# Will this change to a Trainium2 kernel pass its check?

The kernel runs 3 model parts in a row (dcn, ernie, nllbd) on the 8 cores of one Trainium2 chip. It is written with Tile and Bass and kept as a source tree under src/, which a build step joins into one file. The check builds it, runs it in the instruction-level simulator with the race detector on, and compares the outputs with a reference. The source before the change passes.

## The change

~~~diff
--- a/src/common/fibers.py
+++ b/src/common/fibers.py
@@ -1,11 +1,21 @@
-def weave(pattern, **fibers):
-    for letter in pattern.replace(" ", ""):
-        if letter.isupper():
-            run(fibers[letter.lower()])
-        else:
-            next(fibers[letter], None)
-    for fiber in fibers.values():
-        run(fiber)
+class Weave:
+    def __init__(self, **fibers):
+        self.fibers, self.done = fibers, set()
+    def add(self, **fibers):
+        assert not self.fibers.keys() & fibers.keys()
+        self.fibers.update(fibers)
+    def play(self, pattern):
+        for letter in pattern.replace(" ", ""):
+            name = letter.lower()
+            assert name not in self.done, f"fiber {name} is over"
+            if letter.isupper():
+                run(self.fibers[name])
+                self.done.add(name)
+            elif next(self.fibers[name], self) is self:
+                self.done.add(name)
+    def finish(self):
+        for name in self.fibers.keys() - self.done:
+            assert next(self.fibers[name], self) is self, f"fiber {name} has steps left"
 def run(*fibers):
     for fiber in fibers:
         for _ in fiber:
--- a/src/dcn/deep.py
+++ b/src/dcn/deep.py
@@ -23,10 +23,14 @@
         ex.scatter(k.arena[f"dcn.part_all{half}"][:], part[:])
 def reduce(k, half):
     parts, h, bias = k.arena[f"dcn.part_all{half}"], k.arena["dcn.h2T"], k.vec.column("dcn_b_d2")
-    total = k.tmp([P, 512], F32, "half32")
-    for n in (4, 2):
-        k.nc.vector.tensor_add(parts[:, :n, :], parts[:, :n, :], parts[:, n : 2 * n, :])
-    k.nc.vector.tensor_add(total[:], parts[:, 0, :], parts[:, 1, :])
+    if half == 0:
+        total = k.tmp([P, 512], F32, "half32")
+        for n in (4, 2):
+            k.nc.vector.tensor_add(parts[:, :n, :], parts[:, :n, :], parts[:, n : 2 * n, :])
+        k.nc.vector.tensor_add(total[:], parts[:, 0, :], parts[:, 1, :])
+    else:
+        total = k.arena.bank("acc", [P, 512], F32)
+        accumulate(k, total[:], [(k.arena["ident"][:], parts[:, r, :]) for r in range(8)])
     for m in range(4):
         c = 4 * half + m
         k.nc.scalar.activation(h[:, c, :], total[:, P * m : P * (m + 1)], ACT.Relu, bias=bias[:, c : c + 1])
--- a/src/dcn/out.py
+++ b/src/dcn/out.py
@@ -11,15 +11,13 @@
 def output(k, stats):
     nc, y, x3, gain = k.nc, k.arena["dcn.y"], k.arena["dcn.x3"], k.arena["dcn.gain"]
     mean, rstd = moments(k, stats, P, EPS)
+    ss, junk = k.tmp([P, 2], F32, "sums"), k.tmp([P, 512], BF16, "half16")
     acc = project(k, k.arena["dcn.h2T"], k.weight("dcn.w_d3"), P, 8, ["dcn_b_d3", "dcn_b_n"])
-    ss, junk = k.tmp([P, 2], F32, "sums"), k.tmp([P, 512], BF16, "half16")
     normed = [k.tmp([P, 512], F32, "half32") for _ in HALVES]
     for xn, at in zip(normed, HALVES):
-        nc.vector.tensor_scalar(out=xn[:], in0=x3[:, at], scalar1=mean, scalar2=rstd, op0=ALU.subtract, op1=ALU.mult)
-    for xn, at, engine in zip(normed, HALVES, (nc.gpsimd, nc.vector)):
-        engine.tensor_mul(xn[:], xn[:], gain[:, at])
+        nc.vector.scalar_tensor_tensor(out=xn[:], in0=x3[:, at], scalar=mean, in1=gain[:, at], op0=ALU.subtract, op1=ALU.mult)
     for n, (xn, a, at) in enumerate(zip(normed, acc, HALVES)):
-        nc.vector.tensor_add(y[:, at], a[:], xn[:])
+        nc.vector.scalar_tensor_tensor(out=y[:, at], in0=xn[:], scalar=rstd, in1=a[:], op0=ALU.mult, op1=ALU.add)
         nc.scalar.activation(junk[:], y[:, at], ACT.Square, accum_out=ss[:, n : n + 1])
     nc.vector.tensor_add(ss[:, :1], ss[:, :1], ss[:, 1:])
     return ss
--- a/src/schedule.py
+++ b/src/schedule.py
@@ -1,6 +1,6 @@
 from src.common import consts
 from src.common.exchange import opened
-from src.common.fibers import run, weave
+from src.common.fibers import Weave, run
 from src.common.shapes import BF16
 from src.dcn import cross, deep, hand
 from src.dcn import out as dcn_out
@@ -58,34 +58,49 @@
         run(qkv.block(k, 0))
         at("ernie.attn0")
         k.late.load(k.nc.sync)
-        weave("amqaqmamqaqmaqma", a=attention.block(k, 0), q=qkv.block(k, 1), m=memory.keys_values(k))
-        run(attn_out.block(k, ex, 0))
+        w = Weave(
+            m=memory.keys_values(k),
+            a=attention.block(k, 0),
+            o=attn_out.block(k, ex, 0),
+            x=mid.block(k, ex, 0),
+            f=ffn.block(k, ex, 0),
+            p=ernie_out.block(k, ex, 0),
+        )
+        _second_block(k, ex, w)
+        _third_block(k, ex, w)
+        w.add(n=nllbd.layer(k, ex, at))
+        w.play("ama mam aqaqa oooO")
         at("ernie.attn1")
-        weave("aqaqaqaq xx aqaa", a=attention.block(k, 1), q=qkv.block(k, 2), x=mid.block(k, ex, 0))
+        w.play("qqQ bmbM b xb X bB ttT")
         hand.gather(k, ex, 0)
-        run(attn_out.block(k, ex, 1))
+        w.play("fff r")
+        at("ernie.ffn0")
+        w.play("fffF rrrR yY")
+        k.late.turn()
+        w.play("pP")
         hand.gather(k, ex, 2)
-        k.late.turn()
-        f0 = ffn.block(k, ex, 0)
-        next(f0)
-        at("ernie.ffn0")
-        weave("fafaffafafaa", f=f0, a=attention.block(k, 2))
-        at("ernie.mid1")
-        run(mid.block(k, ex, 1), attn_out.block(k, ex, 2))
         at("ernie.out0")
-        run(ernie_out.block(k, ex, 0))
+        w.play("cc n gc n c n g n c n C n gg uu n uU gG n z n Z n vvv n s n S n vv n v V n h n H nnN")
         hand.gather(k, ex, 3)
-        _tail(k, ex, at)
-def _tail(k, ex, at):
-    fibers = dict(
-        n=nllbd.layer(k, ex, at),
-        f=ffn.block(k, ex, 1),
-        m=mid.block(k, ex, 2),
-        o=ernie_out.block(k, ex, 1),
-        g=ffn.block(k, ex, 2),
-        p=ernie_out.block(k, ex, 2),
+        w.finish()
+def _second_block(k, ex, w):
+    w.add(
+        q=qkv.block(k, 1),
+        b=attention.block(k, 1),
+        t=attn_out.block(k, ex, 1),
+        y=mid.block(k, ex, 1),
+        g=ffn.block(k, ex, 1),
+        s=ernie_out.block(k, ex, 1),
     )
-    weave("ff nf nf nf nf nF nm nM n o ng nO ng ng ng ng nG n p nP", **fibers)
+def _third_block(k, ex, w):
+    w.add(
+        r=qkv.block(k, 2),
+        c=attention.block(k, 2),
+        u=attn_out.block(k, ex, 2),
+        z=mid.block(k, ex, 2),
+        v=ffn.block(k, ex, 2),
+        h=ernie_out.block(k, ex, 2),
+    )
 def run_all(k):
     at = lambda stage: k.stream.advance(stage)
     with k.tc.manual_schedule():
~~~

## Review

The diff rewrites the order in src/schedule.py: the weave function becomes a Weave class, the fibers of the three ernie blocks interleave differently, and k.late.turn moves. What does the current schedule do at each stage before and after run(qkv.block(k, 0))?

~~~text
$ cat -n src/schedule.py | sed -n '1,80p'
1	from src.common import consts
2	from src.common.exchange import opened
3	from src.common.fibers import run, weave
4	from src.common.shapes import BF16
5	from src.dcn import cross, deep, hand
6	from src.dcn import out as dcn_out
7	from src.dcn import x as dcn_x
8	from src.ernie import attention, attn_out, ffn, mid, qkv, rope
9	from src.ernie import out as ernie_out
10	from src.ernie.config import BLOCKS
11	from src.nllbd import flow as nllbd
12	from src.nllbd import memory
13	ORDER = [
14	    ("start", "dcn.x"), ("dcn.deep1",), ("dcn.deep2",), ("dcn.cross1",), ("dcn.out",), ("dcn.hand",), ("nllbd.memory",), ("ernie.attn0",),
15	    ("ernie.attn1", "ernie.mid0"), ("ernie.attn2", "ernie.ffn0", "ernie.mid1"),
16	    ("ernie.out0", "ernie.ffn1", "ernie.mid2", "ernie.out1", "ernie.ffn2", "ernie.out2", "nllbd.self", "nllbd.self_out",
17	     "nllbd.cross", "nllbd.cross_out", "nllbd.ffn", "nllbd.out"),
18	]
19	def _start(k):
20	    k.nc.scalar.preload_act_table_set("natural_log_exp_and_others")
21	    k.stream.advance("start")
22	    k.vec.load(k.nc.scalar)
23	    rope.load(k)
24	    k.stream.advance("dcn.x")
25	    consts.build(k)
26	    dcn_x.load(k)
27	def _dcn(k, at):
28	    received = [k.arena[f"dcn.{n}"][:] for n in ("z_all", "part_all0", "part_all1")]
29	    with opened(k, len(received), received) as ex:
30	        for n in range(2):
31	            dcn_x.turn(k, n)
32	            if n == 0:
33	                k.vec.turn()
34	            cross.first(k, ex, n)
35	            deep.first(k, n)
36	        dcn_x.turn_own(k)
37	        deep.second(k, ex)
38	        rope.tables(k)
39	        cross.begin(k)
40	        dcn_out.gain(k)
41	        run(cross.second(k))
42	        at("dcn.cross1")
43	        for half in range(2):
44	            deep.reduce(k, half)
45	        return dcn_out.output(k, cross.third(k))
46	def _received(k):
47	    names = ["nllbd.x"] + [f"nllbd.{n}_all" for n in ("mix", "o", "cmix", "co", "part", "sum")]
48	    names += [f"ernie.{n}_all{b}" for n in ("in", "o", "h", "d") for b in range(BLOCKS)]
49	    return [k.arena[n][:] for n in names] + [t[:, :] for t in (*k.y0_all, *k.y1_all)]
50	def _layers(k, at, ss):
51	    k.y0_all = [k.nc.dram_tensor(f"y0_all{j}", [256, 1024], BF16) for j in range(hand.PIECES)]
52	    k.y1_all = [k.nc.dram_tensor(f"y1_all{b}", [256, 1024], BF16) for b in range(BLOCKS)]
53	    at("dcn.hand")
54	    with opened(k, len(_received(k)), _received(k)) as ex:
55	        hand.send(k, ex, ss)
56	        hand.gather(k, ex, 1)
57	        at("nllbd.memory")
58	        run(qkv.block(k, 0))
59	        at("ernie.attn0")
60	        k.late.load(k.nc.sync)
61	        weave("amqaqmamqaqmaqma", a=attention.block(k, 0), q=qkv.block(k, 1), m=memory.keys_values(k))
62	        run(attn_out.block(k, ex, 0))
63	        at("ernie.attn1")
64	        weave("aqaqaqaq xx aqaa", a=attention.block(k, 1), q=qkv.block(k, 2), x=mid.block(k, ex, 0))
65	        hand.gather(k, ex, 0)
66	        run(attn_out.block(k, ex, 1))
67	        hand.gather(k, ex, 2)
68	        k.late.turn()
69	        f0 = ffn.block(k, ex, 0)
70	        next(f0)
71	        at("ernie.ffn0")
72	        weave("fafaffafafaa", f=f0, a=attention.block(k, 2))
73	        at("ernie.mid1")
74	        run(mid.block(k, ex, 1), attn_out.block(k, ex, 2))
75	        at("ernie.out0")
76	        run(ernie_out.block(k, ex, 0))
77	        hand.gather(k, ex, 3)
78	        _tail(k, ex, at)
79	def _tail(k, ex, at):
80	    fibers = dict(
~~~

The printed schedule shows the old stage marks ernie.mid1 and ernie.attn1 and four gathers, and the diff drops the mark ernie.mid1. The diff's new fiber letters and k.arena.bank calls raise the question: where are banks and yields used in src/ernie?

~~~text
$ grep -rnE 'bank\(|yield|def (tmp|accumulate|project|block|layer|keys_values|advance|turn|gather)|ORDER|tile_pool' src
src/main.py:12:from src.schedule import ORDER, run_all
src/main.py:20:    last = ORDER[-1][-1]
src/main.py:28:        k = Kernel(tc, ins, outs, Arena(sbuf, psum, bufs, ORDER), work)
src/ernie/rope.py:12:def turn(k, out, raw, ps, b):
src/ernie/mid.py:5:def block(k, ex, b):
src/ernie/mid.py:9:    acc = k.arena.bank("aux", [P, 8, 32], F32)
src/ernie/mid.py:18:    yield
src/ernie/mid.py:19:    ss = k.arena.bank("aux", [P, 32], F32)
src/ernie/attention.py:8:    s = k.arena.bank("wide", [P, 1024], F32) if n > 512 else k.arena.bank("score", [P, 512], F32)
src/ernie/attention.py:19:        ps = k.arena.bank("tp", [P, n, P], F32)
src/ernie/attention.py:23:def block(k, b):
src/ernie/attention.py:34:    def turn(l, heads):
src/ernie/attention.py:38:        acc = k.arena.bank("aux", [P, HEADS, P], F32)
src/ernie/attention.py:42:    yield
src/ernie/attention.py:44:    yield
src/ernie/attention.py:46:    yield
src/ernie/attention.py:48:    yield
src/ernie/attention.py:50:    yield
src/ernie/ffn.py:15:def block(k, ex, b):
src/ernie/ffn.py:20:        acc = k.arena.bank("dense", [P, 2, 8, 32], F32)
src/ernie/ffn.py:26:    yield
src/ernie/ffn.py:30:    yield
src/ernie/ffn.py:34:    yield
src/ernie/ffn.py:37:        acc = k.arena.bank("dense", [P, 2, 8, 32], F32)
src/ernie/ffn.py:43:            yield
src/ernie/attn_out.py:4:def block(k, ex, b):
src/ernie/attn_out.py:8:        acc = k.arena.bank("dense", [P, 2, 256], F32)
src/ernie/attn_out.py:15:            yield
src/ernie/qkv.py:6:def block(k, b):
src/ernie/qkv.py:14:        acc = k.arena.bank("dense", [P, 2, 2, 8, 16], F32)
src/ernie/qkv.py:19:        yield
src/ernie/qkv.py:21:        ps = k.arena.bank("dense", [P, n, 256], F32)
src/ernie/qkv.py:24:        yield
src/ernie/qkv.py:25:    ps = k.arena.bank("tp", [P, 2, P], BF16)
src/ernie/out.py:3:def block(k, ex, b):
src/ernie/out.py:5:    acc = k.arena.bank("aux", [P, 256], F32)
src/ernie/out.py:11:    yield
src/ernie/out.py:12:    ps = k.arena.bank("tp", [32, 8, P], BF16)
src/nllbd/cross_attn.py:7:    yield from norm.turned(k, hT, k.arena["nllbd.x1"], "c")
src/nllbd/cross_attn.py:8:    yield
(102 lines in all)
~~~

The listing shows banks dense, aux, tp, wide and score shared by the fibers; it was cut at 40 lines, so definitions outside src/ernie are not yet shown. attention.block yields five times in sight. From that grep: what do the attention fiber's steps open, in which banks and tmp slots?

~~~text
$ cat -n src/ernie/attention.py | sed -n '1,60p'
1	from src.common.evac import copy
2	from src.common.matmul import accumulate
3	from src.common.shapes import BF16, F32, P
4	from src.common.softmax import exponentials, scaled_identity
5	from src.ernie.config import HEADS, SCALE
6	def _scores(k, q, l, tile):
7	    n, kT = P * (tile + 1), k.arena["ernie.kT"]
8	    s = k.arena.bank("wide", [P, 1024], F32) if n > 512 else k.arena.bank("score", [P, 512], F32)
9	    for lo in range(0, n, 512):
10	        hi = min(n, lo + 512)
11	        k.nc.tensor.matmul(s[:, lo:hi], q[:, P * l : P * (l + 1)], kT[:, lo:hi], start=True, stop=hi < n)
12	        if hi == n:
13	            k.nc.tensor.matmul(s[:, n - P : n], k.arena["ident"][:], k.arena["mask"][:], start=False, stop=True)
14	    return s[:, :n]
15	def _turned(k, out, probs, total, tile, head):
16	    diag = scaled_identity(k, total, P)
17	    for r0 in range(0, tile + 1, 4):
18	        n = min(4, tile + 1 - r0)
19	        ps = k.arena.bank("tp", [P, n, P], F32)
20	        for r in range(n):
21	            accumulate(k, ps[:, r, :], [(probs[:, P * (r0 + r) : P * (r0 + r + 1)], diag[:])])
22	        copy(k, out[:, r0 : r0 + n, head, :], ps[:])
23	def block(k, b):
24	    q, v = k.q[b], k.arena["ernie.v"]
25	    mixT = k.mixed[b] = k.tmp([P, HEADS, 256], BF16, "mixed")
26	    turned = [k.tmp([P, 6, HEADS, P], BF16, "probsT") for _ in range(2)]
27	    def start(l):
28	        out = []
29	        for head in range(HEADS):
30	            s = _scores(k, q[:, head, :], l, 2 * b + l)
31	            probs = k.tmp([P, 768], BF16, "probs")
32	            out.append((probs, exponentials(k, probs[:, : s.shape[1]], s, P, SCALE)))
33	        return out
34	    def turn(l, heads):
35	        for head, (probs, total) in enumerate(heads):
36	            _turned(k, turned[l], probs, total, 2 * b + l, head)
37	    def mix(l):
38	        acc = k.arena.bank("aux", [P, HEADS, P], F32)
39	        accumulate(k, acc[:], [(v[:, r, :], turned[l][:, r]) for r in range(2 * b + l + 1)])
40	        copy(k, mixT[:, :, P * l : P * (l + 1)], acc[:])
41	    first = start(0)
42	    yield
43	    turn(0, first)
44	    yield
45	    second = start(1)
46	    yield
47	    mix(0)
48	    yield
49	    turn(1, second)
50	    yield
51	    mix(1)
~~~

The diff calls k.arena.bank("acc", ...) in deep.reduce, with the bank's size and rotation unknown. Where is bank defined, and where are Arena, tmp and the acc bank set and used?

~~~text
$ grep -rnE '"acc"|class |def (bank|tmp|accumulate|advance|__getitem__)|bufs=|pool\(|_stage|mm_queue' src
src/main.py:24:        tc.sbuf_pool(name="arena", bufs=1) as sbuf,
src/main.py:25:        tc.sbuf_pool(name="work", bufs=2) as work,
src/main.py:26:        tc.psum_pool(name="banks", bufs=1) as psum,
src/dcn/cross.py:8:    acc = k.arena.bank("acc", [P, 4, P], F32)
src/dcn/deep.py:9:        acc = k.arena.bank("acc", [P, 4, P], F32)
src/dcn/deep.py:19:                acc = k.arena.bank("acc", [P, 4, P], F32)
src/dcn/out.py:8:        acc = k.arena.bank("acc", [P, 512], F32)
src/common/arena.py:6:    "acc": (0, 1, 2, 3),
src/common/arena.py:15:class Buf:
src/common/arena.py:57:class Arena:
src/common/arena.py:63:    def __getitem__(self, name):
src/common/arena.py:68:    def bank(self, ring, shape, dtype):
src/common/stream.py:6:class Load:
src/common/stream.py:18:class Weight:
src/common/stream.py:22:    def __getitem__(self, at):
src/common/stream.py:25:class Stream:
src/common/stream.py:31:    def advance(self, stage):
src/common/vectors.py:4:class Vectors:
src/common/matmul.py:2:def accumulate(k, out, pairs):
src/common/exchange.py:5:class Exchange:
src/common/kernel.py:2:class Kernel:
src/common/kernel.py:9:    def tmp(self, shape, dtype, tag):
src/common/kernel.py:11:        return self.work.tile(list(shape), dtype, tag=tag, name=f"{tag}_{self.count}", bufs=1 if tag in SINGLE else 2)
src/build.py:43:class Module:
src/build.py:112:            self.edit(n.lineno, line.index(n.name.encode(), line.index(b"class " if isinstance(n, ast.ClassDef) else b"def ", n.col_offset) + 4), n.name, self.prefix + n.name)
~~~

attention.block allocates mixed and two probsT tiles at its first step; tmp gives one slot for tags in SINGLE and two otherwise. The acc ring holds banks 0 to 3. From the line of Arena.bank: which banks does each ring hold, and how does a ring rotate?

~~~text
$ cat -n src/common/arena.py | sed -n '1,80p'
1	from dataclasses import dataclass
2	from src.common.shapes import BANK, BF16, nbytes
3	ARENA_BYTES = 155 * 1024
4	RESTS = (4, 3, 2, 1, 0)
5	RINGS = {
6	    "acc": (0, 1, 2, 3),
7	    "rows": (4, 5, 0, 1),
8	    "score": (0, 1, 2, 3),
9	    "wide": (0, 2),
10	    "dense": (4, 5),
11	    "tp": (6, 7),
12	    "aux": (6, 7),
13	}
14	@dataclass(frozen=True)
15	class Buf:
16	    name: str
17	    shape: tuple
18	    first: str
19	    last: str
20	    dtype: object = BF16
21	    @property
22	    def size(self):
23	        return -(-nbytes(self.shape, self.dtype) // 32) * 32
24	def _slack(placed, lo, hi, first, last):
25	    slack = 99
26	    for o, size, f, l in placed:
27	        if o < hi and lo < o + size:
28	            gap = max(first - l, f - last)
29	            if gap <= 0:
30	                return None
31	            slack = min(slack, gap)
32	    return slack
33	def _place(bufs, at, limit, rest):
34	    placed, out = [], {}
35	    for b in bufs:
36	        first, last = at[b.first], at[b.last]
37	        assert first <= last, b
38	        spots = []
39	        for o in sorted({0} | {o + size for o, size, _, _ in placed}):
40	            slack = _slack(placed, o, o + b.size, first, last)
41	            if slack is not None:
42	                spots.append((o + b.size > limit, -min(slack, rest), o))
43	        out[b.name] = min(spots)[2]
44	        placed.append((out[b.name], b.size, first, last))
45	    return out, max(bufs, key=lambda b: out[b.name] + b.size)
46	def solve(bufs, order, limit=ARENA_BYTES, rounds=60):
47	    at = {s: i for i, stages in enumerate(order) for s in stages}
48	    for rest in RESTS:
49	        todo = sorted(bufs, key=lambda b: (-b.size, at[b.first], b.name))
50	        for _ in range(rounds):
51	            out, top = _place(todo, at, limit, rest)
52	            if out[top.name] + top.size <= limit:
53	                return out
54	            todo.remove(top)
55	            todo.insert(0, top)
56	    raise AssertionError(f"the arena is too small: {top.name} ends at {out[top.name] + top.size}")
57	class Arena:
58	    def __init__(self, sbuf, psum, bufs, order):
59	        self.sbuf, self.psum = sbuf, psum
60	        self.bufs = {b.name: b for b in bufs}
61	        self.offsets = solve(bufs, order)
62	        self.tiles, self.turn = {}, {}
63	    def __getitem__(self, name):
64	        if name not in self.tiles:
65	            b = self.bufs[name]
66	            self.tiles[name] = self.sbuf.tile(list(b.shape), b.dtype, offset=self.offsets[name], name=name.replace(".", "_"))
67	        return self.tiles[name]
68	    def bank(self, ring, shape, dtype):
69	        i = self.turn[ring] = self.turn.get(ring, -1) + 1
70	        starts = RINGS[ring]
71	        return self.psum.tile(list(shape), dtype, offset=starts[i % len(starts)] * BANK, name=f"{ring}{i}")
~~~

arena.py shows rings overlapping: tp and aux both take banks 6 and 7, acc and score share 0 to 3, rows adds 4, 5, 0, 1; arena offsets follow ORDER. Hazard one: bank sharing across yields. Hazard two: k.tmp slots held across yields by interleaved fibers. Who in src/nllbd requests which tag?

~~~text
$ grep -rnE 'k\.tmp\(|SINGLE|self\.work|bank\(' src/nllbd
src/nllbd/cross_attn.py:6:    hT = k.tmp([P, 8, ROWS], BF16, "turned")
src/nllbd/norm.py:7:    xn = k.tmp([ROWS, 1024], BF16, "row16")
src/nllbd/norm.py:22:    acc = k.arena.bank("aux", [P, ROWS], F32)
src/nllbd/memory.py:11:    acc = k.arena.bank("dense", [P, MEMORY], F32)
src/nllbd/memory.py:15:    acc = k.arena.bank("dense", [P, 3, P], F32)
src/nllbd/self_attn.py:9:    hT = k.tmp([P, 8, ROWS], BF16, "turned")
src/nllbd/self_attn.py:13:    acc = k.arena.bank("aux", [P, ROWS], F32)
src/nllbd/self_attn.py:15:    kT = k.tmp([P, ROWS], BF16, "keys")
src/nllbd/self_attn.py:17:    acc = k.arena.bank("aux", [ROWS, P], F32)
src/nllbd/self_attn.py:20:    v = k.tmp([ROWS, P], BF16, "values")
src/nllbd/ffn.py:9:    hT = k.tmp([P, 8, ROWS], BF16, "turned")
src/nllbd/ffn.py:12:    hid = k.tmp([P, 4, ROWS], BF16, "hidden")
src/nllbd/ffn.py:14:        acc = k.arena.bank("aux", [P, 2, ROWS], F32)
src/nllbd/ffn.py:22:        acc = k.arena.bank("rows", [ROWS, 512], F32)
src/nllbd/attn_out.py:6:    acc = k.arena.bank("aux", [ROWS, P], F32)
src/nllbd/attend.py:9:    probsT = k.tmp([tile, tiles, HEADS, ROWS], BF16, "probsT")
src/nllbd/attend.py:12:        s = k.arena.bank("score", [ROWS, n], F32)
src/nllbd/attend.py:17:        probs = k.tmp([ROWS, n], BF16, "probs")
src/nllbd/attend.py:22:        ps = k.arena.bank("tp", [tile, tiles, ROWS], F32)
src/nllbd/attend.py:28:        acc = k.arena.bank("aux", [P, ROWS], F32)
src/nllbd/out.py:6:    acc = k.arena.bank("aux", [ROWS, P], F32)
~~~

From the grep hit at src/common/kernel.py line 11, tmp chooses its slot count by SINGLE. Which tags are in SINGLE?

~~~text
$ cat -n src/common/kernel.py | sed -n '1,40p'
1	SINGLE = ("stats", "moments", "keys", "values", "yT", "gate512", "exp512", "silu512", "gate256", "exp256", "silu256", "hidden0", "hidden1", "hidden2")
2	class Kernel:
3	    def __init__(self, tc, ins, outs, arena, work):
4	        self.tc, self.nc, self.ins, self.outs = tc, tc.nc, ins, outs
5	        self.arena, self.work = arena, work
6	        self.count, self.marks, self.q, self.mixed = 0, {}, {}, {}
7	    def weight(self, name):
8	        return self.stream.weight(name)
9	    def tmp(self, shape, dtype, tag):
10	        self.count += 1
11	        return self.work.tile(list(shape), dtype, tag=tag, name=f"{tag}_{self.count}", bufs=1 if tag in SINGLE else 2)
~~~

The lines read show probs and probsT are outside SINGLE, so each has two slots, and nllbd/attend.py asks for both tags at lines 9 and 17 while attention.block holds them across yields. The diff puts n steps between c steps. Which nllbd function bodies and yields decide the n step where attend runs?

~~~text
$ grep -rnE 'yield|^def |^    for |    at\(|attend|^    k\.|_out\.|^HEADS|attn\.' src/nllbd
src/nllbd/cross_attn.py:3:from src.nllbd.attend import attend
src/nllbd/cross_attn.py:5:def mix(k, ex):
src/nllbd/cross_attn.py:7:    yield from norm.turned(k, hT, k.arena["nllbd.x1"], "c")
src/nllbd/cross_attn.py:8:    yield
src/nllbd/cross_attn.py:10:    yield
src/nllbd/cross_attn.py:12:    yield from attend(k, k.arena["nllbd.cmix"], k.arena["nllbd.kcT"][:], [vc[:, r, :] for r in range(3)], P, causal=False)
src/nllbd/norm.py:5:def turned(k, hT, x, which):
src/nllbd/norm.py:9:    yield
src/nllbd/norm.py:11:    for half in range(2):
src/nllbd/norm.py:20:def queries(k, hT, weight, bias):
src/nllbd/norm.py:26:    k.nc.vector.scalar_tensor_tensor(out=k.arena["nllbd.q"][:], in0=both, scalar=b, in1=heads, op0=ALU.add, op1=ALU.mult)
src/nllbd/config.py:3:HEADS = 2
src/nllbd/flow.py:2:def layer(k, ex, at):
src/nllbd/flow.py:3:    at("nllbd.self")
src/nllbd/flow.py:4:    yield from self_attn.mix(k, ex)
src/nllbd/flow.py:5:    yield
src/nllbd/flow.py:6:    at("nllbd.self_out")
src/nllbd/flow.py:7:    yield from attn_out.add(k, ex, "o", "nllbd.mix_all", "nllbd.x", "nllbd.x1")
src/nllbd/flow.py:8:    at("nllbd.cross")
src/nllbd/flow.py:9:    yield from cross_attn.mix(k, ex)
src/nllbd/flow.py:10:    yield
src/nllbd/flow.py:11:    at("nllbd.cross_out")
src/nllbd/flow.py:12:    yield from attn_out.add(k, ex, "co", "nllbd.cmix_all", "nllbd.x1", "nllbd.x2")
src/nllbd/flow.py:13:    at("nllbd.ffn")
src/nllbd/flow.py:14:    yield from ffn.partial(k, ex)
src/nllbd/flow.py:15:    yield
src/nllbd/flow.py:16:    at("nllbd.out")
src/nllbd/flow.py:17:    yield from out.output(k, ex)
src/nllbd/memory.py:5:def keys_values(k):
src/nllbd/memory.py:7:    for b in range(3):
src/nllbd/memory.py:10:        yield
src/nllbd/memory.py:13:    k.nc.scalar.activation(k.arena["nllbd.kcT"][:], acc[:], ACT.Identity, bias=k.vec.column("nllbd_b_ck"))
src/nllbd/memory.py:14:    yield
src/nllbd/memory.py:16:    for b in range(3):
src/nllbd/self_attn.py:5:from src.nllbd.attend import attend
src/nllbd/self_attn.py:7:def mix(k, ex):
src/nllbd/self_attn.py:10:    yield from norm.turned(k, hT, k.arena["nllbd.x"][:ROWS, :], "a")
src/nllbd/self_attn.py:11:    yield
src/nllbd/self_attn.py:22:    yield
src/nllbd/self_attn.py:23:    yield from attend(k, k.arena["nllbd.mix"], kT[:], [v[:]], ROWS, causal=True)
(58 lines in all)
~~~

The yields show self_attn.mix reaching attend in n step 4 (norm.py 9, self_attn.py 11 and 22 end steps 1 to 3), and the diff's order puts step 4 between c steps 4 and 5, while two probs tiles await turn(1). Does attend, from self_attn.py line 23, request probs in its first step?

~~~text
$ cat -n src/nllbd/attend.py | sed -n '1,45p'
1	from src.common.evac import copy
2	from src.common.matmul import accumulate
3	from src.common.shapes import BF16, F32, P
4	from src.common.softmax import exponentials, scaled_identity
5	from src.nllbd.config import HEADS, ROWS, SCALE
6	def attend(k, out, kT, values, tile, causal):
7	    q, n = k.arena["nllbd.q"], kT.shape[1]
8	    tiles = len(values)
9	    probsT = k.tmp([tile, tiles, HEADS, ROWS], BF16, "probsT")
10	    heads = []
11	    for h in range(HEADS):
12	        s = k.arena.bank("score", [ROWS, n], F32)
13	        terms = [(q[:, h, :], kT)]
14	        if causal:
15	            terms.append((k.arena["ident"][:, :ROWS], k.arena["mask"][:, :ROWS]))
16	        accumulate(k, s[:], terms)
17	        probs = k.tmp([ROWS, n], BF16, "probs")
18	        heads.append((probs, exponentials(k, probs[:], s[:], ROWS, SCALE)))
19	    yield
20	    for h, (probs, total) in enumerate(heads):
21	        diag = scaled_identity(k, total, ROWS)
22	        ps = k.arena.bank("tp", [tile, tiles, ROWS], F32)
23	        for r in range(tiles):
24	            accumulate(k, ps[:, r, :], [(probs[:, tile * r : tile * (r + 1)], diag[:])])
25	        copy(k, probsT[:, :, h, :], ps[:])
26	    yield
27	    for h in range(HEADS):
28	        acc = k.arena.bank("aux", [P, ROWS], F32)
29	        accumulate(k, acc[:], [(values[r], probsT[:, r, h, :]) for r in range(tiles)])
30	        at = slice(64 * h, 64 * (h + 1))
31	        copy(k, out[at, :], acc[at, :])
~~~

It does: attend.py 9 and 17 request one probsT and two probs before the first yield, so n step 4 asks for probs while turn(1) is still to come. Another open hazard is the diff's assertion that a fiber is over. How many yields do the ernie fibers have, loops included?

~~~text
$ grep -rnE '^ +(yield|for .*:$|if .*:$)' src
src/ernie/rope.py:4:    for i, name in enumerate(("ernie_cos", "ernie_sin")):
src/ernie/rope.py:7:    for i, name in enumerate(("ernie.cos", "ernie.sin")):
src/ernie/mid.py:18:    yield
src/ernie/attention.py:9:    for lo in range(0, n, 512):
src/ernie/attention.py:12:        if hi == n:
src/ernie/attention.py:17:    for r0 in range(0, tile + 1, 4):
src/ernie/attention.py:20:        for r in range(n):
src/ernie/attention.py:29:        for head in range(HEADS):
src/ernie/attention.py:35:        for head, (probs, total) in enumerate(heads):
src/ernie/attention.py:42:    yield
src/ernie/attention.py:44:    yield
src/ernie/attention.py:46:    yield
src/ernie/attention.py:48:    yield
src/ernie/attention.py:50:    yield
src/ernie/ffn.py:21:        for i, (w, j) in enumerate(parts):
src/ernie/ffn.py:26:    yield
src/ernie/ffn.py:30:    yield
src/ernie/ffn.py:34:    yield
src/ernie/ffn.py:36:    for m in range(0, 8, 2):
src/ernie/ffn.py:38:        for j in range(2):
src/ernie/ffn.py:42:        if m < 6:
src/ernie/ffn.py:43:            yield
src/ernie/attn_out.py:7:    for m in range(0, 8, 2):
src/ernie/attn_out.py:9:        for j in range(2):
src/ernie/attn_out.py:12:        for j in range(2):
src/ernie/attn_out.py:14:        if m < 6:
src/ernie/attn_out.py:15:            yield
src/ernie/qkv.py:13:    for lo in (0, 2):
src/ernie/qkv.py:15:        for i in range(2):
src/ernie/qkv.py:19:        yield
src/ernie/qkv.py:20:    for lo, n, out in ((0, 2, q[:]), (2, 1, kT[:, 256 * b : 256 * (b + 1)].unsqueeze(1))):
src/ernie/qkv.py:24:        yield
src/ernie/qkv.py:26:    for l in range(2):
src/ernie/out.py:8:    for odd in range(2):
src/ernie/out.py:11:    yield
src/ernie/out.py:13:    for c in range(8):
src/ernie/out.py:16:    if b == 0:
src/ernie/out.py:23:    for odd in range(2):
src/ernie/out.py:24:        for l in range(2):
src/nllbd/cross_attn.py:7:    yield from norm.turned(k, hT, k.arena["nllbd.x1"], "c")
(185 lines in all)
~~~

The loops grep covers the lengths of the ernie fibers; it was cut before most of src/nllbd. attend.py line 4 imports exponentials and scaled_identity from softmax. Which engines run exponentials and scaled_identity?

~~~text
$ cat -n src/common/softmax.py | sed -n '1,40p'
1	from src.common.shapes import ACT, ALU, AXIS_X, BF16, F32, P
2	def exponentials(k, out, scores, rows, scale):
3	    nc = k.nc
4	    shift, total = k.tmp([rows, 1], F32, "shift"), k.tmp([rows, 1], F32, "total")
5	    nc.vector.reduce_max(out=shift[:], in_=scores, axis=AXIS_X)
6	    nc.vector.tensor_scalar(out=shift[:], in0=shift[:], scalar1=-scale, scalar2=None, op0=ALU.mult)
7	    nc.scalar.activation(out, scores, ACT.Exp, bias=shift[:], scale=scale, accum_out=total[:])
8	    return total
9	def scaled_identity(k, total, rows):
10	    inverse, diag = k.tmp([rows, 1], F32, "inverse"), k.tmp([rows, rows], BF16, "diag")
11	    k.nc.vector.reciprocal(inverse[:], total[:])
12	    k.nc.vector.tensor_scalar(out=diag[:], in0=k.arena["ident"][:rows, :rows], scalar1=inverse[:], scalar2=None, op0=ALU.mult)
13	    return diag
~~~

The ernie yield counts in ffn.py, attn_out.py, qkv.py and out.py fit the diff's patterns; the nllbd counts past line 40 were cut, so they stay open. attend's exp runs on nc.scalar. What do the Tile pages say happens when a third tile of a two-slot tag is requested before the first tile's last use?

~~~text
$ grep -rnE '[Dd]eadlock|waits? (for|until|on).*(slot|release|tile)|(slot|buffer)s?.*(releas|reus|rotat)' docs
(library or docs, not printed)
~~~

The docs search showed, in 02-tile.md line 206, that inside a manual_schedule region, on the engines it orders, a written order in which an instruction needs a pool slot freed only by a later instruction of its own engine stops the compile. Still open: the engine of evac.copy, the total of nllbd yields and the arena lifetimes. Does the changed kernel deadlock on the probs slots?

## Verdict

1. The change interleaves attention.block(k, 2), letter c, with nllbd.layer, letter n. Before, weave finished that attention fiber before _tail started n.
2. kernel.py 1-11 gives the tags probs and probsT two slots each, since neither is in SINGLE. attention.py 29-33 takes two probs tiles in start(1), c step 3, and turn(1), c step 5, reads them at line 21.
3. self_attn.mix yields at norm.py 9 and self_attn.py 11 and 22, so attend starts in n step 4. The new order is c c n g c n c n g n c: n step 4 stands between c steps 4 and 5. attend.py 17 then requests two more probs tiles while both slots await turn(1).
4. probsT is less critical: mix(0), c step 4, has already read the first tile, whose slot attend.py 9 takes.
5. The Exp of softmax.py 7 on nc.scalar must wait for the matmuls of turn(1). For tile 5, attention.py 17-22 needs two tp banks per head, and RINGS gives tp two. The second head's matmuls need the first head's copies. A copy on nc.scalar stands behind the waiting second Exp, which closes a cycle. evac.copy was not read, so its engine is likely, not shown.
6. The ernie yields fit the patterns. Still open: the nllbd yield total against the new assertion, the arena lifetimes without the ernie.mid1 mark, the acc banks in deep.reduce, and the dcn/out.py arithmetic. The probs slots weigh most: deadlock.

Forecast: deadlock.

## The check

~~~text
tile_stack_dcn_ernie_nllbd.py: 45 modules, 1207 lines
E   concourse.bass_interp.DeadlockException: Deadlock detected!
E   Tile probs_141_1736 (needed by I-1741, InstActivation from src/common/softmax.py:7) is waiting for a slot of tag 'probs' of pool 'work' (bufs=2); all of that tag's slots are held by probs_129_1631, probs_138_1727.
E   Tile tp42_1766 (needed by I-1767, InstMatmult from src/common/matmul.py:5) is waiting for a slot of tag 'offset=12288 bytes=2048 bufs=1 align_bytes=32' of pool 'banks' (bufs=1); all of that tag's slots are held by tp40_1752.
E   If the tiles on a line above must be live at the same time, raise bufs= for their tag or give some of them another tag.
E   If tiles on the same bytes must be live at the same time, give one of them other bytes, for example with offset= or a larger ring window.
Core 0 deadlocked waiting for tile slot probs_141_1736 (space=SB, bytes=196608, tag=Some("probs_work_98")) in I-1741
Core 0 deadlocked waiting for tile slot tp42_1766 (space=PSUM, bytes=262144, tag=Some("offset=12288 bytes=2048 bufs=1 align_bytes=32_banks_101")) in I-1767
(cores stuck: [0]; every core's waits and its program are in check.log)
1 failed
~~~

## Finding the cause

The check answered that the kernel deadlocks at build on probs_141 and tp42, with probs slots held by probs_129 and probs_138. The engine of copy stayed open, and it decides how the tp bank stays held. Which engine or rotation does evac.py give copy?

~~~text
$ grep -rnE . src/common/evac.py
1:def copy(k, dst, src):
2:    k.turn = getattr(k, "turn", 0) + 1
3:    if k.turn % 2:
4:        k.nc.vector.tensor_copy(dst, src)
5:    else:
6:        k.nc.scalar.copy(dst, src)
~~~

The pattern of n steps needs care, since the nllbd counts were cut before. Which yields and conditions do the nllbd files hold, so that the total number of n steps can be compared with the changed pattern?

~~~text
$ grep -rnE 'yield|for .*:$|if .*:$' src/nllbd
src/nllbd/cross_attn.py:7:    yield from norm.turned(k, hT, k.arena["nllbd.x1"], "c")
src/nllbd/cross_attn.py:8:    yield
src/nllbd/cross_attn.py:10:    yield
src/nllbd/cross_attn.py:12:    yield from attend(k, k.arena["nllbd.cmix"], k.arena["nllbd.kcT"][:], [vc[:, r, :] for r in range(3)], P, causal=False)
src/nllbd/norm.py:9:    yield
src/nllbd/norm.py:11:    for half in range(2):
src/nllbd/norm.py:13:        for i in range(4):
src/nllbd/norm.py:16:            if half:
src/nllbd/flow.py:4:    yield from self_attn.mix(k, ex)
src/nllbd/flow.py:5:    yield
src/nllbd/flow.py:7:    yield from attn_out.add(k, ex, "o", "nllbd.mix_all", "nllbd.x", "nllbd.x1")
src/nllbd/flow.py:9:    yield from cross_attn.mix(k, ex)
src/nllbd/flow.py:10:    yield
src/nllbd/flow.py:12:    yield from attn_out.add(k, ex, "co", "nllbd.cmix_all", "nllbd.x1", "nllbd.x2")
src/nllbd/flow.py:14:    yield from ffn.partial(k, ex)
src/nllbd/flow.py:15:    yield
src/nllbd/flow.py:17:    yield from out.output(k, ex)
src/nllbd/memory.py:7:    for b in range(3):
src/nllbd/memory.py:10:        yield
src/nllbd/memory.py:14:    yield
src/nllbd/memory.py:16:    for b in range(3):
src/nllbd/self_attn.py:10:    yield from norm.turned(k, hT, k.arena["nllbd.x"][:ROWS, :], "a")
src/nllbd/self_attn.py:11:    yield
src/nllbd/self_attn.py:22:    yield
src/nllbd/self_attn.py:23:    yield from attend(k, k.arena["nllbd.mix"], kT[:], [v[:]], ROWS, causal=True)
src/nllbd/ffn.py:10:    yield from norm.turned(k, hT, k.arena["nllbd.x2"], "m")
src/nllbd/ffn.py:11:    yield
src/nllbd/ffn.py:13:    for pair in (0, 2):
src/nllbd/ffn.py:15:        for j in range(2):
src/nllbd/ffn.py:17:        for j in range(2):
src/nllbd/ffn.py:19:    yield
src/nllbd/ffn.py:21:    for n, at in enumerate(HALVES):
src/nllbd/attn_out.py:11:    yield
src/nllbd/attend.py:11:    for h in range(HEADS):
src/nllbd/attend.py:14:        if causal:
src/nllbd/attend.py:19:    yield
src/nllbd/attend.py:20:    for h, (probs, total) in enumerate(heads):
src/nllbd/attend.py:23:        for r in range(tiles):
src/nllbd/attend.py:26:    yield
src/nllbd/attend.py:27:    for h in range(HEADS):
(41 lines in all)
~~~

evac.py lines 3 to 6 put every second copy on nc.scalar, so such a copy can stand behind the waiting Exp. The yields printed sum to 18 before out.py, so 18 n steps before N stay within the fiber. Does starting attend after turn(1) cure the deadlock?

The message names probs_141, written by the Exp of softmax.py line 7, with both slots of tag probs held by probs_129 and probs_138, and tp42 waiting for the bank of tp40. The pattern the change put in src/schedule.py plays n step 4 between c steps 4 and 5. attention.py line 31 has already taken two probs tiles in start(1), and turn(1), c step 5, still has to read them. attend takes two more at attend.py line 17. The first Exp got the slot freed by the first head; the second waits for probs_129, likely the second head's tile. That head's matmuls need the bank of tp40, whose copy evac.py line 6 can put on nc.scalar, behind the waiting Exp. In this order the two slots do not serve both fibers.

~~~diff
--- a/src/schedule.py
+++ b/src/schedule.py
@@ -80,7 +80,7 @@
         w.play("pP")
         hand.gather(k, ex, 2)
         at("ernie.out0")
-        w.play("cc n gc n c n g n c n C n gg uu n uU gG n z n Z n vvv n s n S n vv n v V n h n H nnN")
+        w.play("cc n gc n c n g c n C n n gg uu n uU gG n z n Z n vvv n s n S n vv n v V n h n H nnN")
         hand.gather(k, ex, 3)
         w.finish()
 def _second_block(k, ex, w):
~~~

The probs deadlock should go away, since c step 5 now reads its two tiles before attend asks for new ones. The number of n steps is unchanged, so no assertion of Weave should fire from it. The check likely passes; the arena lifetimes, the acc banks and dcn/out.py are not verified.

~~~text
tile_stack_dcn_ernie_nllbd.py: 45 modules, 1207 lines
Relative error of output 0 in the simulator: 3.268e-03
Relative error of output 1 in the simulator: 4.743e-03
Relative error of output 2 in the simulator: 5.932e-03
1 passed
~~~

## Why

In src/schedule.py the changed pattern plays n step 4, where attend requests two probs tiles, before c step 5, where turn(1) reads the two from start(1). The tag has two slots. The build deadlocked: probs_141 waited while probs_129 and probs_138 held them, and tp42 waited for the bank of tp40. The link between the waits is inferred, not isolated by a run: evac.py puts every second copy on nc.scalar, where the copy of tp40 may stand behind the waiting Exp. The patch moved n step 4 behind c step 5, still before the last c step, and n step 5 behind that one; the check then passed. In the source before the change and in the passing version, the attend of self_attn.mix starts after turn(1) of attention block 2; in the failing one it started before.

Read before the verdict: src/schedule.py:1-80, src/ernie/attention.py:1-60, src/common/arena.py:1-80, src/common/kernel.py:1-40, src/nllbd/attend.py:1-45, src/common/softmax.py:1-40.
